# Will this change to a Trainium2 kernel pass its check?

The kernel runs 4 model parts in a row (deberta, fastc, griffin, zamba) on the 8 cores of one Trainium2 chip. It is written with Tile and Bass and kept as a source tree under src/, which a build step joins into one file. The check builds it, runs it in the instruction-level simulator with the race detector on, and compares the outputs with a reference. The source before the change passes.

## The change

~~~diff
--- a/src/common/consts.py
+++ b/src/common/consts.py
@@ -12,7 +12,8 @@
             t[c, EDGE + i] = 0 <= 96 * c - 4 + i < 768
     return t
 class Consts:
-    def __init__(self, nc, arena):
+    def __init__(self, nc, arena, pid):
+        self.pid = pid
         put = lambda name, shape, dtype=BF16: arena.place(CONSTS, name, shape, dtype)
         flip = np.eye(P, dtype=np.float32)
         eye, anti = nc.inline_tensor(flip, name="eye_c"), nc.inline_tensor(flip[::-1].copy(), name="anti_c")
@@ -40,6 +41,5 @@
         nc.gpsimd.memset(self.root[:], -0.5)
         self.table = put("table", [P, TABLE], F32)
         core = nc.inline_tensor(core_table(), name="core_c")
-        self.pid = nc.partition_id()
         nc.sync.dma_start(out=self.table[:], in_=core[bass.ds(self.pid, 1), :].partition_broadcast(P))
 
--- a/src/schedule.py
+++ b/src/schedule.py
@@ -24,16 +24,13 @@
     dram = lambda name, shape: g.nc.dram_tensor(name, shape, BF16)
     g.y_all = [dram("y0_all", [8, OWN, 768]), dram("y1_all", [8, OWN, 512]), dram("y2_all", [512, 8, 128]), dram("y3_all", [256, 8, 256])]
 def run(g):
+    pid = g.nc.partition_id()
     place(g)
     de_load.first(g)
-    g.c = Consts(g.nc, g.arena)
-    g.loads |= za_plan.loads(g.ins, g.c.pid)
+    g.c = Consts(g.nc, g.arena, pid)
+    g.loads |= za_plan.loads(g.ins, pid)
     de_load.slots(g)
     de_load.run(g)
-    fc_load.clear(g)
-    gr_load.clear(g)
-    fc_load.run(g)
-    gr_load.run(g)
     deberta(g)
     fastc(g)
     griffin(g)
@@ -41,6 +38,10 @@
 def deberta(g):
     d = g.deberta
     de_project.run(g)
+    fc_load.clear(g)
+    gr_load.clear(g)
+    fc_load.run(g)
+    gr_load.run(g)
     with Exchange(g.tc, [d.mixr[:]]) as x:
         de_attend.run(g)
         x.scatter(0, recut(d.mixt[:, 0:ROWS], [d.mixt[:].ap[0], [OWN, 8], [1, ROWS]]), "R p S a -> S p R a")
~~~

## Review

The change moves partition_id ahead of place and moves fc_load and gr_load clears and runs after de_project.run. This read asks what src/schedule.py places and in which order the stages run.

~~~text
$ cat -n src/schedule.py | sed -n '1,80p'
1	from concourse import mybir
2	from src.common import stream, tables
3	from src.common.arena import BF16, WORK, recut
4	from src.common.consts import Consts
5	from src.common.exchange import Exchange
6	from src.deberta import attend as de_attend, ffn as de_ffn, load as de_load, mix as de_mix, plan as de_plan, project as de_project
7	from src.deberta.config import HALO, OWN, ROWS
8	from src.fastc import attend as fc_attend, close as fc_close, conv as fc_conv, half as fc_half, load as fc_load, plan as fc_plan, project as fc_project
9	from src.griffin import enter as gr_enter, load as gr_load, mlp as gr_mlp, plan as gr_plan, recur as gr_recur, rows as gr_rows
10	from src.griffin.config import CHUNKS, MAIN, TAIL_AT
11	from src.zamba import close as za_close, enter as za_enter, load as za_load, mix as za_mix, plan as za_plan
12	ACT = mybir.ActivationFunctionType
13	def place(g):
14	    g.loads = de_plan.loads(g.ins) | fc_plan.loads(g.ins) | gr_plan.loads(g.ins)
15	    shift = lambda plan, by: {n: (at + by, *rest) for n, (at, *rest) in plan.items()}
16	    fc_at = max(de_plan.END, za_plan.END)
17	    gr_at = fc_at + fc_plan.END
18	    work = gr_at + gr_plan.END
19	    lay = lambda name, consts, at, plan: g.arena.lay(name, shift(consts, at) | shift(plan, work), WORK)
20	    g.deberta = lay("de", de_plan.CONSTS, 0, de_plan.WORK)
21	    g.fastc = lay("fc", fc_plan.CONSTS, fc_at, fc_plan.WORK)
22	    g.griffin = lay("gr", gr_plan.CONSTS, gr_at, gr_plan.WORK)
23	    g.zamba = lay("za", za_plan.CONSTS, 0, za_plan.WORK)
24	    dram = lambda name, shape: g.nc.dram_tensor(name, shape, BF16)
25	    g.y_all = [dram("y0_all", [8, OWN, 768]), dram("y1_all", [8, OWN, 512]), dram("y2_all", [512, 8, 128]), dram("y3_all", [256, 8, 256])]
26	def run(g):
27	    place(g)
28	    de_load.first(g)
29	    g.c = Consts(g.nc, g.arena)
30	    g.loads |= za_plan.loads(g.ins, g.c.pid)
31	    de_load.slots(g)
32	    de_load.run(g)
33	    fc_load.clear(g)
34	    gr_load.clear(g)
35	    fc_load.run(g)
36	    gr_load.run(g)
37	    deberta(g)
38	    fastc(g)
39	    griffin(g)
40	    zamba(g)
41	def deberta(g):
42	    d = g.deberta
43	    de_project.run(g)
44	    with Exchange(g.tc, [d.mixr[:]]) as x:
45	        de_attend.run(g)
46	        x.scatter(0, recut(d.mixt[:, 0:ROWS], [d.mixt[:].ap[0], [OWN, 8], [1, ROWS]]), "R p S a -> S p R a")
47	    tables.fetch(g, ACT.Gelu_apprx_tanh)
48	    de_mix.run(g)
49	    stream.feed(g, 5, 11, 1)
50	    fc_load.prepare(g)
51	    de_ffn.run(g)
52	    stream.feed(g, 12, 14)
53	    tables.fetch(g, ACT.Silu)
54	def fastc(g):
55	    d, f = g.deberta, g.fastc
56	    fc_half.run(g, 1)
57	    tables.fetch(g, ACT.Exp)
58	    za_load.run(g)
59	    with Exchange(g.tc, [f.kts[:], f.vs[0:OWN, :, :]]) as x:
60	        fc_project.keys(g)
61	        x.gather(0, f.own[:].rearrange("p k t -> p (k t)"), "R p f -> S p R f")
62	        x.gather(1, f.v[HALO : HALO + OWN, :], "R p f -> S p R f")
63	    fc_project.queries(g)
64	    with Exchange(g.tc, [g.y_all[0][:, :, :]]) as x:
65	        fc_attend.run(g)
66	        x.gather(0, d.y[HALO : HALO + OWN, :], "R p f -> S R p f")
67	    stream.feed(g, 15, 23, 2)
68	    tables.fetch(g, ACT.Sigmoid)
69	    fc_conv.run(g)
70	    stream.feed(g, 24, 25)
71	    fc_half.run(g, 2)
72	    stream.feed(g, 26, 26)
73	def griffin(g):
74	    f, r, sp = g.fastc, g.griffin, g.nc.sync
75	    for t in (r.u, r.tail_u):
76	        g.nc.gpsimd.memset(t[:, 0:3], 0.0)
77	    with Exchange(g.tc, [r.h[:]]) as x:
78	        fc_close.run(g)
79	        gr_enter.scale(g)
80	        x.gather(0, r.own[:].rearrange("p k t -> p (k t)"), "R p f -> S p R f")
~~~

The placement gives de at 0, fc behind it and gr behind fc, with work areas shared. This read asks what fc_load.clear, run and prepare write, on which engines, and under which guards.

~~~text
$ cat -n src/fastc/load.py | sed -n '1,70p'
1	import concourse.bass as bass
2	from src.common import stream, vectors
3	from src.common.arena import P
4	from src.common.consts import LANES
5	from src.fastc.config import HALO, KC, OWN, ROWS, TAPS
6	from src.fastc.plan import COLS, FLAT, NCOLS, TAP
7	def run(g):
8	    f, own = g.fastc, g.c.pid * OWN
9	    w = lambda n: g.ins["fastc_" + n]
10	    items = [(f.rows[at : at + w(n).shape[0] // P, :], w(n)[:].rearrange("(k p) -> k p", p=P)) for n, at in COLS.items()]
11	    items += [(f.rows[TAP : TAP + TAPS * KC, :], w("taps")[:, :].rearrange("j (k p) -> (j k) p", p=P))]
12	    items += [(f.flat[LANES[lane] : LANES[lane] + 1, :], w(n)[:].unsqueeze(0)) for n, lane in FLAT.items()]
13	    items += [(f.wide[:, i, :], w(n)[:].unsqueeze(0).partition_broadcast(P)) for i, n in enumerate(("g_out", "b_out"))]
14	    for first, n, at in (((own + 764) % 768, HALO, 0), (own, OWN, HALO), ((own + OWN) % 768, HALO, HALO + OWN)):
15	        items += [(f.turn[at : at + n, i, :], w(name)[bass.ds(first, n), :]) for i, name in enumerate(("cos", "sin"))]
16	    stream.bring(g, "fc_small", g.sem.small[8], g.nc.sync, items)
17	def prepare(g):
18	    nc, f = g.nc, g.fastc
19	    turned, (listed, tapped), doubled = g.sem.pe[0], g.sem.dve[:2], g.sem.act[0]
20	    done = {
21	        (turned, 1): [f.rows[:], g.c.eye[:]],
22	        (listed, 1): [f.cols[:], *g.arena.held(6)],
23	        (tapped, TAPS * KC + 1): [f.taps[:], f.cols[:], f.turn[:]],
24	        (doubled, 1): [f.flat[:], g.c.twice[:]],
25	    }
26	    with g.tc.tile_critical(name="fc_prepare", done=done):
27	        nc.scalar.mul(f.flat[:], f.flat[:], g.c.twice[:]).then_inc(doubled, 1)
28	        vectors.turn(g, f.rows, f.cols, NCOLS, 6, (turned, 1), listed)
29	        nc.vector.tensor_scalar(f.turn[:, 2:4, :], f.turn[:, 0:2, :], 0.125, None, vectors.MULT).then_inc(tapped, 1)
30	        nc.vector.wait_ge(listed, 1)
31	        for j in range(TAPS):
32	            for k in range(KC):
33	                at = TAP + j * KC + k
34	                nc.vector.tensor_scalar(f.taps[:, j, k, :], g.c.eye[:], f.cols[:, at : at + 1], None, vectors.MULT).then_inc(tapped, 1)
35	def clear(g):
36	    f = g.fastc
37	    for t in (f.qz[:], f.u[:, :, 0:HALO], f.u[:, :, HALO + ROWS :], f.vs[OWN:P, :, :], f.pt[OWN:P, :, :, :], f.flat[:]):
38	        g.nc.gpsimd.memset(t, 0.0)
~~~

The placement read did not show what the loads write. This read asks the same of gr_load.clear and gr_load.run.

~~~text
$ cat -n src/griffin/load.py | sed -n '1,70p'
1	from concourse import mybir
2	from src.common import stream, vectors
3	from src.common.arena import P
4	from src.griffin.config import CHUNKS, KI, MAIN, SIDE_BY_SIDE, TAIL, TAIL_AT, TAPS
5	from src.griffin.plan import B_I, B_R, B_U, B_Y, G_M, NCOLS, RATE, RATE0, TAIL_COLS, TAP, W_GATE, W_IN
6	ACT, ALU = mybir.ActivationFunctionType, mybir.AluOpType
7	def clear(g):
8	    r = g.griffin
9	    for t in (r.rows, r.flat, r.w_in_tail, r.w_gate_tail):
10	        g.nc.gpsimd.memset(t[:], 0.0)
11	def run(g):
12	    r, items = g.griffin, []
13	    w = lambda n: g.ins["griffin_" + n]
14	    for at, n in ((B_Y, "b_y"), (B_U, "b_u"), (B_R, "b_r"), (B_I, "b_i"), (RATE, "rate")):
15	        v = w(n)[:].unsqueeze(0)
16	        items += [(r.rows[at : at + 1, 0:MAIN], v[:, 0:MAIN]), (r.rows[at + TAIL_COLS : at + TAIL_COLS + 1, TAIL_AT], v[:, MAIN:])]
17	    items += [(r.rows[RATE0 : RATE0 + 1, 0:TAIL], w("rate")[MAIN : MAIN + TAIL].unsqueeze(0))]
18	    items += [(r.rows[TAP : TAP + TAPS, 0:MAIN], w("taps")[:, 0:MAIN]), (r.rows[TAP + TAIL_COLS : TAP + TAIL_COLS + TAPS, TAIL_AT], w("taps")[:, MAIN:])]
19	    items += [(r.rows[G_M : G_M + 8, :], w("g_m")[:].rearrange("(k p) -> k p", p=P))]
20	    items += [(r.gain[:], w("g_a")[:].rearrange("(h p k) -> p h k", h=2, k=KI))]
21	    for i, n in enumerate(("b_y", "b_u", "b_r", "b_i")):
22	        at = i // 2 * SIDE_BY_SIDE + i % 2 * TAIL_AT.start
23	        items += [(r.flat[0:1, at : at + TAIL], w(n)[MAIN : MAIN + TAIL].unsqueeze(0))]
24	    items += [(r.flat[0:1, 2 * SIDE_BY_SIDE :], w("b_o")[:].unsqueeze(0))]
25	    stream.bring(g, "gr_small", g.sem.small[2], g.nc.sync, items)
26	def prepare(g):
27	    nc, r = g.nc, g.griffin
28	    dve, act = nc.vector, nc.scalar
29	    turned = g.sem.pe[0]
30	    listed, tapped, halved, scaled, joined, gathered = g.sem.dve[:6]
31	    softened = g.sem.act[0]
32	    w_in, w_gate = stream.slot(g, W_IN), stream.slot(g, W_GATE)
33	    done = {
34	        (turned, 1): [r.rows[:], g.c.eye[:]],
35	        (listed, 1): [r.cols[:], *g.arena.held(6)],
36	        (softened, 3): [r.cols[:]],
37	        (tapped, 2 * TAPS): [r.taps[:], r.tail_taps[:]],
38	        (halved, 2): [r.half[:], r.decay[:]],
39	        (scaled, 2 * KI): [],
40	        (joined, 2 * KI): [w_in[:], r.cols[:], r.gain[:]],
41	        (gathered, 4): [r.w_in_tail[:], r.w_gate_tail[:], w_gate[:], w_in[:]],
42	    }
43	    with g.tc.tile_critical(name="gr_prepare", done=done):
44	        vectors.turn(g, r.rows, r.cols, NCOLS, 6, (turned, 1), listed)
45	        act.wait_ge(listed, 1)
46	        for i, at in enumerate((RATE, RATE + TAIL_COLS, RATE0)):
47	            act.activation(r.decay[:, i : i + 1], r.cols[:, at : at + 1], ACT.Softplus).then_inc(softened, 1)
48	        dve.wait_ge(listed, 1)
49	        dve.tensor_scalar(r.half[:], r.cols[:, B_R : B_R + 2], 0.5, None, ALU.mult).then_inc(halved, 1)
50	        for j in range(TAPS):
51	            at = TAP + j
52	            dve.tensor_scalar(r.taps[:, j, :], g.c.eye[:], r.cols[:, at : at + 1], None, ALU.mult).then_inc(tapped, 1)
53	            at += TAIL_COLS
54	            dve.tensor_scalar(r.tail_taps[TAIL_AT, j, :], g.c.eye[TAIL_AT, TAIL_AT], r.cols[TAIL_AT, at : at + 1], None, ALU.mult).then_inc(tapped, 1)
55	        part = lambda i, h, k: w_in[:, ((2 * i + h) * KI + k) * 160 : ((2 * i + h) * KI + k + 1) * 160]
56	        gain = lambda h, k: r.gain[:, h, k : k + 1]
57	        for n, (i, k) in enumerate((i, k) for i in range(2) for k in range(KI)):
58	            dve.tensor_scalar(part(i, 0, k), part(i, 0, k), gain(0, k), None, ALU.mult).then_inc(scaled, 1)
59	            dve.wait_ge(scaled, n + 1)
60	            dve.scalar_tensor_tensor(part(i, 0, k), part(i, 1, k), gain(1, k), part(i, 0, k), ALU.mult, ALU.add).then_inc(joined, 1)
61	        dve.wait_ge(joined, 2 * KI)
62	        for i, to in enumerate((slice(0, TAIL), TAIL_AT)):
63	            for out, w, n, at in ((r.w_in_tail, w_in, KI, 2 * i * KI), (r.w_gate_tail, w_gate, CHUNKS, i * CHUNKS)):
64	                tails = w[:, at * 160 : (at + n) * 160].rearrange("p (k n) -> p k n", k=n)
65	                dve.tensor_copy(out[:, :, to], tails[:, :, MAIN : MAIN + TAIL]).then_inc(gathered, 1)
66	        dve.wait_ge(softened, 3)
67	        dve.tensor_scalar(r.decay[:], r.decay[:], -4.0, None, ALU.mult).then_inc(halved, 1)
~~~

The order of the stages is known from src/schedule.py. This read asks what de_load.first, slots and run do and in which order they use the queues.

~~~text
$ cat -n src/deberta/load.py | sed -n '1,80p'
1	import concourse.bass as bass
2	from src.common import stream
3	from src.common.arena import P, recut
4	from src.deberta.config import D, E, FC, HALO, KC, OWN
5	from src.deberta.plan import B_A, B_DOWN, B_O, B_UP, G_A, W_DOWN, W_O, W_QKV, W_UP
6	def first(g):
7	    d = g.deberta
8	    for i in range(3):
9	        view = g.ins["deberta_x"][i * 2 * P : (i + 1) * 2 * P, :].rearrange("(i p) f -> p i f", p=P)
10	        stream.bring(g, f"de_x{i}", g.sem.small[4 + i], g.nc.sync, [((d.x0, d.x1, d.x2)[i][:], view)])
11	    stream.feed(g, W_QKV, W_QKV)
12	def run(g):
13	    nc, ins, d = g.nc, g.ins, g.deberta
14	    w = lambda n: ins["deberta_" + n]
15	    odd, own = g.c.pid % 2, g.c.pid * OWN
16	    rows = [(d.rows[i : i + 1, at : at + E], w("b_" + n)[bass.ds(first, E)].unsqueeze(0)) for i, n in enumerate("qkv") for at, first in ((0, odd * P), (E, E))]
17	    rows += [(d.rows[at : at + k, :], w(n)[:].rearrange("(k p) -> k p", p=P)) for at, n, k in ((G_A, "g_a", KC), (B_A, "b_a", KC), (B_UP, "b_up", FC))]
18	    stream.bring(g, "de_rows", g.sem.small[0], nc.sync, rows)
19	    stream.bring(g, "de_far", g.sem.small[1], nc.sync, [(d.far_a[:], hankel(g, d.far_a, odd * 2, 0)), (d.far_b[:], hankel(g, d.far_b, 1, 384 - 384 * odd))])
20	    for t in (d.ka[E:P, :], d.kb[0:E, :], d.mixt[:], d.flat[:]):
21	        nc.gpsimd.memset(t, 0.0)
22	    stream.feed(g, W_O, W_UP + 2)
23	    items = [(d.xr[at : at + n, :], w("x")[bass.ds(first, n), :]) for first, n, at in (((own + 764) % 768, HALO, 0), (own, OWN, HALO), ((own + OWN) % 768, HALO, HALO + OWN))]
24	    items += [(d.flat[lane : lane + 1, :], w(n)[:].unsqueeze(0)) for n, lane in (("b_o", B_O), ("b_down", B_DOWN))]
25	    items += [(d.wide[:, i, :], w(n)[:].unsqueeze(0).partition_broadcast(P)) for i, n in enumerate(("g_a", "b_a", "g_m", "b_m"))]
26	    stream.bring(g, "de_small", g.sem.small[7], nc.sync, items)
27	def hankel(g, out, row, first):
28	    far = g.ins["deberta_pos_bias"]
29	    view = far[row : row + 1, bass.ds(first, P)] if isinstance(row, int) else far[bass.ds(row, 1), bass.ds(first, P)]
30	    return recut(view, [[1, P], [1, out.shape[1]]])
31	def slots(g):
32	    d = g.deberta
33	    d.w_qkv, d.w_o = stream.slot(g, W_QKV), stream.slot(g, W_O)
34	    d.w_up, d.w_down = ([stream.slot(g, n + i) for i in range(3)] for n in (W_UP, W_DOWN))
~~~

This read asks what stream.feed and its slots keep as counts and semaphores.

~~~text
$ cat -n src/common/stream.py | sed -n '1,80p'
1	from types import SimpleNamespace
2	from src.common.arena import BF16, P, WEIGHTS, recut
3	UNIT = 2048
4	TURNS = 8
5	PLACES = (
6	    (0, 2, ()), (2, 3, ()), (5, 3, ()), (8, 3, ()), (11, 3, ()), (14, 3, ()),
7	    (17, 3, ()), (20, 3, ()), (23, 2, ()), (25, 2, ()), (0, 2, (0,)), (2, 2, (1,)),
8	    (4, 3, (1, 2)), (7, 3, (2, 3)), (10, 1, (3,)), (11, 2, (4,)), (13, 2, (4, 5)), (15, 2, (5,)),
9	    (17, 2, (6,)), (19, 2, (6, 7)), (21, 2, (7,)), (23, 3, (8, 9)), (0, 3, (10, 11)), (3, 3, (11, 12)),
10	    (6, 2, (12, 13)), (8, 2, (13,)), (10, 2, (14, 15)), (12, 4, (15, 16, 17)), (16, 4, (17, 18, 19)), (20, 2, (19, 20)),
11	    (22, 2, (20, 21)),
12	)
13	def ring(nc, tc, arena):
14	    put = lambda n, first, units: arena.put(f"load{n}", [P, units * UNIT], BF16, WEIGHTS[0] + first * UNIT * 2)
15	    return SimpleNamespace(
16	        slots=[put(n, first, units) for n, (first, units, _) in enumerate(PLACES)],
17	        landed=[tc.alloc_semaphore(f"landed{i}") for i in range(TURNS)],
18	        freed=[tc.alloc_semaphore(f"freed{i}") for i in range(TURNS)],
19	        calm=tc.alloc_semaphore("calm"),
20	    )
21	def slot(g, n):
22	    return g.ring.slots[n]
23	def feed(g, first, last, calm=0):
24	    for n in range(first, last + 1):
25	        load(g, n, g.loads[n], calm)
26	def free(g, n, reader):
27	    reader.then_inc(g.ring.freed[n % TURNS], 1)
28	def hold(g, calm):
29	    sem = g.sem.small[0]
30	    with g.tc.tile_critical(name=f"hold{calm}", done={(sem, 1): []}):
31	        g.nc.sync.wait_ge(g.ring.calm, calm)
32	        g.nc.sync.sem_inc(sem, 1)
33	def arrived(g, first):
34	    first.then_inc(g.ring.calm, 1)
35	def load(g, n, pieces, calm):
36	    sp, tensor = g.nc.sync, slot(g, n)
37	    landed = g.ring.landed[n % TURNS]
38	    with g.tc.tile_critical(name=f"load{n}", done={(landed, 16 * len(pieces)): [tensor[:]]}):
39	        if calm:
40	            sp.wait_ge(g.ring.calm, calm)
41	        for m in PLACES[n][2]:
42	            sp.wait_ge(g.ring.freed[m % TURNS], m // TURNS + 1)
43	        for first, view, *rest in pieces:
44	            lane, step = (*rest, 0)[:2] if rest else (0, view.shape[-1])
45	            lanes, runs = view.shape[0], [[step, view.shape[1]]] if len(view.shape) == 3 else []
46	            if runs and not step:
47	                lanes, runs = lanes * view.shape[1], []
48	            out = tensor[lane : lane + lanes, first : first + 1]
49	            sp.dma_start(out=recut(out, [out.ap[0], *runs, [1, view.shape[-1]]]), in_=view).then_inc(landed, 16)
50	def rows(w, lo, hi):
51	    return w[lo * P : hi * P, :].rearrange("(k p) n -> p k n", p=P)
52	def cols(w, at, n):
53	    return w[:, at : at + n].rearrange("(k p) n -> p k n", p=P)
54	def rows_inner(w):
55	    return w[:, :].rearrange("(p k) n -> p k n", p=P)
56	def bring(g, name, sem, queue, items):
57	    done = {(sem, 16 * len(items)): list({out.tensor.name: g.arena.whole(out) for out, _ in items}.values())}
58	    with g.tc.tile_critical(name=name, done=done):
59	        for out, view in items:
60	            queue.dma_start(out=out, in_=view).then_inc(sem, 16)
~~~

This read asks what de_project.run issues, which now stands ahead of the clears and loads of fc and gr.

~~~text
$ cat -n src/deberta/project.py | sed -n '1,80p'
1	import concourse.bass as bass
2	from concourse import mybir
3	from src.common import clock, vectors
4	from src.common.arena import BF16, P
5	from src.deberta.config import D, E, KC
6	from src.deberta.plan import B_K, B_Q, COLS
7	Q, K, V = range(3)
8	ACT, ALU = mybir.ActivationFunctionType, mybir.AluOpType
9	def run(g):
10	    nc, d, arena = g.nc, g.deberta, g.arena
11	    turned, projected = g.sem.pe[:2]
12	    laid_a, keyed = g.sem.act[:2]
13	    laid_d, queried, listed, packed_d = g.sem.dve[:4]
14	    packed = g.sem.pool[0]
15	    done = {
16	        (turned, 7): [d.x0[:], d.x1[:], d.x2[:], d.rows[:], g.c.eye[:]],
17	        (laid_a, 3): [d.xt[:], *arena.held(4)],
18	        (laid_d, 3): [d.xt[:], *arena.held(5)],
19	        (packed, 4): [d.w[:], d.w_qkv[:]],
20	        (packed_d, 2): [d.w[:], d.w_qkv[:]],
21	        (projected, 4): [d.xt[:], d.w[:], g.c.ones[:]],
22	        (listed, 1): [d.cols[:], *arena.held(6)],
23	        (queried, 3): [d.qt[:], d.qb[:], d.cols[:], *arena.held(0, 2)],
24	        (keyed, 4): [d.ka[:], d.kb[:], d.cols[:], *arena.held(1, 3)],
25	    }
26	    with g.tc.tile_critical(name="de_project", done=done):
27	        pack(g, nc.gpsimd, Q, packed)
28	        pack(g, nc.gpsimd, V, packed)
29	        clock.keep(g, 0, 12)
30	        for i in range(6):
31	            turn_x(g, i, turned, laid_a, laid_d)
32	        pack(g, nc.vector, K, packed_d)
33	        for j in range(2):
34	            project(g, j, (packed, packed_d), laid_a, laid_d, projected)
35	            if j == 0:
36	                vectors.turn(g, d.rows, d.cols, COLS, 6, (turned, 7), listed)
37	            finish(g, j, listed, projected, queried, keyed)
38	        nc.vector.wait_ge(queried, 2)
39	        nc.vector.tensor_copy(d.qb[:], d.qt[:, bass.ds(g.c.pid % 2 * 384, 384)]).then_inc(queried, 1)
40	def pack(g, engine, n, packed):
41	    d = g.deberta
42	    w = d.w_qkv[:, n * 1152 : (n + 1) * 1152].rearrange("p (k m) -> p k m", k=KC)
43	    engine.tensor_copy(d.w[:, n, :, 0:E], w[:, :, bass.ds(g.c.pid % 2 * P, E)]).then_inc(packed, 1)
44	    engine.tensor_copy(d.w[:, n, :, E:P], w[:, :, E:P]).then_inc(packed, 1)
45	def turn_x(g, i, turned, laid_a, laid_d):
46	    nc, d = g.nc, g.deberta
47	    bank = g.arena.bank(4 + i % 2, BF16)[:, 0:D].rearrange("p (k t) -> p k t", k=KC)
48	    laid, engine, copy = (laid_d, nc.vector, nc.vector.tensor_copy) if i % 2 else (laid_a, nc.scalar, nc.scalar.copy)
49	    if i >= 2:
50	        nc.tensor.wait_ge(laid, i // 2)
51	    for k in range(KC):
52	        last = nc.tensor.transpose(bank[:, k, :], (d.x0, d.x1, d.x2)[i // 2][:, i % 2, :].rearrange("p (f k) -> p k f", k=KC)[:, k, :], g.c.eye[:])
53	    last.then_inc(turned, 1)
54	    engine.wait_ge(turned, i + 1)
55	    copy(d.xt[:, :, i * P : (i + 1) * P], bank).then_inc(laid, 1)
56	def project(g, j, packed, laid_a, laid_d, projected):
57	    pe, d = g.nc.tensor, g.deberta
58	    pe.wait_ge(laid_a, 2 + j)
59	    pe.wait_ge(laid_d, 1 + 2 * j)
60	    for n in range(2):
61	        pe.wait_ge(packed[n], 2)
62	        for k in range(KC):
63	            last = pe.matmul(g.arena.bank(2 * j + n)[:, 0:384], lhsT=d.w[:, n, k, :], rhs=d.xt[:, k, j * 384 : j * 384 + 384], start=k == 0, stop=k == KC - 1)
64	        last.then_inc(projected, 1)
65	def finish(g, j, listed, projected, queried, keyed):
66	    nc, d, half = g.nc, g.deberta, slice(j * 384, j * 384 + 384)
67	    for engine in (nc.vector, nc.scalar):
68	        engine.wait_ge(listed, 1)
69	    nc.vector.wait_ge(projected, 2 * j + 1)
70	    nc.vector.tensor_scalar(d.qt[:, half], g.arena.bank(2 * j)[:, 0:384], d.cols[:, B_Q : B_Q + 1], 0.125, ALU.add, ALU.mult).then_inc(queried, 1)
71	    nc.scalar.wait_ge(projected, 2 * j + 2)
72	    for k, lanes in ((d.ka, slice(0, E)), (d.kb, slice(E, P))):
73	        nc.scalar.activation(k[lanes, half], g.arena.bank(2 * j + 1)[lanes, 0:384], ACT.Identity, bias=d.cols[lanes, B_K : B_K + 1]).then_inc(keyed, 1)
~~~

Hazards now named: first, fc and gr tiles sharing bytes with deberta tiles; second, counts on sem.small[8] and sem.small[2]; third, gpsimd and sync order around de_project; fourth, the early partition_id. de_project waits on its own counts in the lines read. This read asks where the deberta tiles lie.

~~~text
$ cat -n src/deberta/plan.py | sed -n '1,80p'
1	from src.common.arena import BF16, F32, P
2	from src.common.stream import cols, rows, rows_inner
3	from src.deberta.config import D, E, FC, KC, ROWS, T
4	B_O, B_DOWN = 0, 1
5	B_Q, B_K, B_V, G_A, B_A, B_UP = 0, 1, 2, 3, 9, 15
6	COLS = 39
7	W_QKV, W_O, W_UP, W_DOWN = 0, 1, 2, 5
8	NEXT = 8
9	CONSTS = {
10	    "rows": (0, [40, P], BF16),
11	    "cols": (256, [P, 40], F32),
12	    "far_a": (416, [P, 1408], BF16),
13	    "far_b": (3232, [P, 1024], BF16),
14	    "flat": (5280, [P, D], BF16),
15	    "wide": (6816, [P, 4, D], BF16),
16	    "xr": (12960, [ROWS, D], BF16),
17	}
18	END = 14496
19	WORK = {
20	    "x0": (0, [P, 2, D], BF16),
21	    "x1": (3072, [P, 2, D], BF16),
22	    "x2": (6144, [P, 2, D], BF16),
23	    "pt": (0, [P, 2, 6, 384], BF16),
24	    "xt": (9216, [P, KC, T], BF16),
25	    "hid": (9216, [P, FC, ROWS], BF16),
26	    "hi": (14208, [ROWS, D], BF16),
27	    "lo": (15744, [ROWS, D], BF16),
28	    "w": (18432, [P, 3, KC, P], BF16),
29	    "res": (18432, [ROWS, D], F32),
30	    "qt": (23040, [P, T], BF16),
31	    "qb": (24576, [P, 384], BF16),
32	    "cen": (23040, [ROWS, D], BF16),
33	    "ka": (25344, [P, T], BF16),
34	    "x1t": (25344, [P, KC, ROWS], BF16),
35	    "v": (26880, [P, 6, P], BF16),
36	    "y": (26880, [ROWS, D], BF16),
37	    "p": (37024, [P, 3, T], BF16),
38	    "diag": (31488, [P, 2, P], BF16),
39	    "stat": (32000, [P, 9, 4], F32),
40	    "mixt": (32160, [P, 776], BF16),
41	    "mixr": (33728, [P, 8, ROWS], BF16),
42	    "bn": (35392, [ROWS, 2, 6], F32),
43	    "mv": (35456, [ROWS, 4], F32),
44	    "kb": (35488, [P, T], BF16),
45	}
46	def loads(ins):
47	    w = lambda n: ins["deberta_w_" + n]
48	    out = {W_QKV: [(n * 1152, rows_inner(w(c))) for n, c in enumerate("qkv")]}
49	    heads = w("o")[:, :].rearrange("(i h e) n -> e i h n", i=4, h=3)
50	    out[W_O] = [(j * D, heads[:, :, h, :], lane, 2 * D) for j in range(2) for h, lane in ((2 * j, 0), (1, E))]
51	    for i in range(3):
52	        out[W_UP + i] = [(0, cols(w("up"), 1024 * i, 1024))]
53	        out[W_DOWN + i] = [(0, rows(w("down"), 8 * i, 8 * i + 8))]
54	    return out
~~~

The sharing of bytes is open. This read asks where the fastc tiles that clear and run write are placed.

~~~text
$ cat -n src/fastc/plan.py | sed -n '1,80p'
1	from src.common.arena import BF16, F32, P
2	from src.common.stream import cols, rows
3	from src.fastc.config import D, F, FC, HEADS, KC, OWN, ROWS, T, TAPS
4	COLS = {n: KC * i for i, n in enumerate(("g_f1", "b_f1", "g_a", "b_a", "g_c", "b_c", "g_dw", "b_dw", "g_f2", "b_f2"))}
5	TAP = 10 * KC
6	COLS |= {"b_f1up": TAP + TAPS * KC, "b_f2up": TAP + TAPS * KC + FC, "b_pw1": TAP + TAPS * KC + 2 * FC}
7	NCOLS = COLS["b_pw1"] + 2 * KC
8	FLAT = {n: i for i, n in enumerate(("b_f1down", "b_q", "b_k", "b_v", "b_f2down", "b_o", "b_pw2"))}
9	F1_UP, F1_DOWN, W_QKV, W_MID, W_PW2, F2_UP, F2_DOWN = 8, 10, 12, 13, 14, 15, 17
10	NEXT = 19
11	CONSTS = {
12	    "rows": (0, [P, P], BF16),
13	    "cols": (256, [P, NCOLS], F32),
14	    "flat": (736, [P, D], BF16),
15	    "wide": (1760, [P, 2, D], BF16),
16	    "turn": (3808, [ROWS, 4, 32], BF16),
17	    "taps": (4096, [P, TAPS, KC, P], BF16),
18	}
19	END = 13312
20	WORK = {
21	    "cen": (0, [ROWS, D], BF16),
22	    "ht": (1024, [P, KC, ROWS], BF16),
23	    "hid": (1856, [P, FC, ROWS], BF16),
24	    "bn": (5184, [ROWS, 1, 6], F32),
25	    "mv": (5216, [ROWS, 4], F32),
26	    "qk": (5248, [ROWS, 2, D], BF16),
27	    "by": (7296, [ROWS, 2, D], F32),
28	    "qz": (41632, [P, HEADS, ROWS], BF16),
29	    "own": (13056, [P, KC, OWN], BF16),
30	    "v": (13824, [ROWS, D], BF16),
31	    "kts": (14848, [P, 8, KC * OWN], BF16),
32	    "vs": (43296, [P, 8, D], BF16),
33	    "p": (29184, [ROWS, 3, T], BF16),
34	    "diag": (33792, [ROWS, 2, ROWS], BF16),
35	    "pt": (51488, [P, 2, 8, ROWS], BF16),
36	    "stat": (37536, [ROWS, HEADS, 4], F32),
37	    "mixt": (37664, [P, KC, ROWS], BF16),
38	    "gate": (38496, [P, KC, ROWS], F32),
39	    "u": (54816, [P, KC, ROWS + 8], BF16),
40	    "u2": (11392, [P, KC, ROWS], BF16),
41	    "t": (7296, [ROWS, D], F32),
42	    "y": (55712, [ROWS, D], BF16),
43	}
44	def loads(ins):
45	    w = lambda n: ins["fastc_w_" + n]
46	    out = {}
47	    for n, up, down in ((1, F1_UP, F1_DOWN), (2, F2_UP, F2_DOWN)):
48	        for i in range(2):
49	            out[up + i] = [(0, cols(w(f"f{n}up"), 1024 * i, 1024))]
50	            out[down + i] = [(0, rows(w(f"f{n}down"), 8 * i, 8 * i + 8))]
51	    out[W_QKV] = [(n * KC * D, rows(w(c), 0, KC)) for n, c in enumerate("qkv")]
52	    out[W_MID] = [(0, rows(w("pw1"), 0, KC)), (KC * 2 * D, rows(w("o"), 0, KC))]
53	    out[W_PW2] = [(0, rows(w("pw2"), 0, KC))]
54	    return out
~~~

The sharing of bytes is open for griffin as well. This read asks where rows, flat, w_in_tail, w_gate_tail and gain of griffin are placed.

~~~text
$ cat -n src/griffin/plan.py | sed -n '1,80p'
1	from src.common.arena import BF16, F32, P
2	from src.common.stream import rows
3	from src.griffin.config import CHUNKS, D, IN, KD, KF, KI, OWN, SIDE_BY_SIDE, T, TAIL, TAPS
4	B_Y, B_U, B_R, B_I, RATE, TAP = 0, 1, 2, 3, 4, 5
5	TAIL_COLS, RATE0 = 9, 18
6	G_M = 19
7	NCOLS = 27
8	W_IN, W_GATE, W_O, W_MLP, W_DOWN = 19, 20, 21, 23, 24
9	CONSTS = {
10	    "rows": (0, [P, P], BF16),
11	    "cols": (256, [P, NCOLS], F32),
12	    "half": (384, [P, 2], F32),
13	    "decay": (416, [P, 3], F32),
14	    "gain": (448, [P, 2, KI], BF16),
15	    "flat": (480, [P, 2 * SIDE_BY_SIDE + D], BF16),
16	    "taps": (2944, [P, TAPS, P], BF16),
17	    "tail_taps": (3968, [SIDE_BY_SIDE, TAPS, TAIL], BF16),
18	    "w_in_tail": (4288, [P, KI, SIDE_BY_SIDE], BF16),
19	    "w_gate_tail": (5120, [P, CHUNKS, SIDE_BY_SIDE], BF16),
20	}
21	END = 7200
22	WORK = {
23	    "hs": (0, [104, IN], BF16),
24	    "own": (1024, [P, KI, 96], BF16),
25	    "ss": (1792, [104, 4], F32),
26	    "x": (1856, [OWN, IN], BF16),
27	    "mixr": (2880, [P, CHUNKS, OWN], BF16),
28	    "sq2": (4160, [OWN, 2, IN], F32),
29	    "xh": (8256, [OWN, 2, D], BF16),
30	    "ht": (12352, [P, KD, OWN], BF16),
31	    "xt": (13376, [P, KD, OWN], BF16),
32	    "h": (14848, [P, 8, KI * 96], BF16),
33	    "act": (14848, [P, 2, 256], BF16),
34	    "hid0": (15872, [P, KF, 256], BF16),
35	    "hid1": (17408, [P, KF, 256], BF16),
36	    "us": (20992, [P, CHUNKS, T], BF16),
37	    "hs2": (20992, [P, 8, KD * OWN], BF16),
38	    "side": (31232, [P, T], BF16),
39	    "tail_side": (32256, [SIDE_BY_SIDE, T], BF16),
40	    "u": (33280, [P, 3 + T], BF16),
41	    "tail_u": (34336, [SIDE_BY_SIDE, 3 + T], BF16),
42	    "uc": (35392, [P, T], BF16),
43	    "tail_uc": (36416, [SIDE_BY_SIDE, T], BF16),
44	    "mix": (37440, [P, T], BF16),
45	    "tail_mix": (38464, [SIDE_BY_SIDE, T], BF16),
46	    "th": (39488, [SIDE_BY_SIDE, 2, 256], F32),
47	    "xts": (41632, [P, 8, OWN], BF16),
48	    "keep": (43296, [P, 2, T], F32),
49	    "gate": (47392, [P, 2, T], F32),
50	    "feed": (51488, [P, 2, T], F32),
51	    "part0": (43296, [P, KD, 256], BF16),
52	    "part1": (47392, [P, KD, 256], BF16),
53	    "parts0": (51488, [P, 8, 256], BF16),
54	    "parts1": (55584, [P, 8, 256], BF16),
55	    "yt0": (59680, [P, 256], BF16),
56	    "yt1": (60192, [P, 256], BF16),
57	    "y0": (42656, [P, 2, P], BF16),
58	    "y1": (27648, [P, 2, P], BF16),
59	}
60	def loads(ins):
61	    w = lambda n: ins["griffin_w_" + n]
62	    out = {W_IN: [], W_GATE: []}
63	    for i, n in enumerate("yu"):
64	        halves = w(n)[:, :].rearrange("(h p k) n -> h p (k n)", h=2, p=P)
65	        out[W_IN] += [((2 * i + h) * KI * 160, halves[h]) for h in range(2)]
66	    for i, n in enumerate("ri"):
67	        out[W_GATE] += by_chunks(w(n), 160, 0, CHUNKS, i * CHUNKS * 160)
68	    for h in range(2):
69	        out[W_O + h] = by_chunks(w("o"), D, 5 * h, 5, 0)
70	    out[W_MLP] = [(i * 8 * 384, rows(w("m" + n), 0, 8)) for i, n in enumerate(("gate", "up"))]
71	    out[W_DOWN] = [(0, rows(w("mdown"), 0, KF))]
72	    return out
73	def by_chunks(matrix, n, first, count, at):
74	    m = matrix[:, :].rearrange("(c q k) n -> c q (k n)", c=8, k=CHUNKS)[:, :, first * n : (first + count) * n]
75	    return [(at, m[:, 0:12, :], 0), (at, m[:, 12:16, :], 96)]
~~~

Deberta work tiles end at 37024 + 3*768*2 = 41632, where f.qz begins. The counts on sem.small are open. This grep asks who uses sem.small over the whole of src, with which index.

~~~text
$ grep -rnE 'small\b|alloc_semaphore|\.pid\b|partition_id' src
src/griffin/rows.py:9:    g.nc.sync.dma_start(out=g.griffin.x[:], in_=y1[bass.ds(g.c.pid * OWN, OWN), :])
src/griffin/load.py:25:    stream.bring(g, "gr_small", g.sem.small[2], g.nc.sync, items)
src/deberta/project.py:39:        nc.vector.tensor_copy(d.qb[:], d.qt[:, bass.ds(g.c.pid % 2 * 384, 384)]).then_inc(queried, 1)
src/deberta/project.py:43:    engine.tensor_copy(d.w[:, n, :, 0:E], w[:, :, bass.ds(g.c.pid % 2 * P, E)]).then_inc(packed, 1)
src/deberta/attend.py:98:    out = d.mixt[lanes, 4 + 384 * m : 388 + 384 * m] if m < 2 else d.mixt[lanes, bass.ds(g.c.pid % 2 * 384 + 4, 384)]
src/deberta/load.py:10:        stream.bring(g, f"de_x{i}", g.sem.small[4 + i], g.nc.sync, [((d.x0, d.x1, d.x2)[i][:], view)])
src/deberta/load.py:15:    odd, own = g.c.pid % 2, g.c.pid * OWN
src/deberta/load.py:18:    stream.bring(g, "de_rows", g.sem.small[0], nc.sync, rows)
src/deberta/load.py:19:    stream.bring(g, "de_far", g.sem.small[1], nc.sync, [(d.far_a[:], hankel(g, d.far_a, odd * 2, 0)), (d.far_b[:], hankel(g, d.far_b, 1, 384 - 384 * odd))])
src/deberta/load.py:26:    stream.bring(g, "de_small", g.sem.small[7], nc.sync, items)
src/schedule.py:30:    g.loads |= za_plan.loads(g.ins, g.c.pid)
src/common/stream.py:17:        landed=[tc.alloc_semaphore(f"landed{i}") for i in range(TURNS)],
src/common/stream.py:18:        freed=[tc.alloc_semaphore(f"freed{i}") for i in range(TURNS)],
src/common/stream.py:19:        calm=tc.alloc_semaphore("calm"),
src/common/stream.py:29:    sem = g.sem.small[0]
src/common/consts.py:43:        self.pid = nc.partition_id()
src/common/consts.py:44:        nc.sync.dma_start(out=self.table[:], in_=core[bass.ds(self.pid, 1), :].partition_broadcast(P))
src/common/sems.py:7:            setattr(self, engine, [tc.alloc_semaphore(f"{engine}{i}") for i in range(count)])
src/common/sems.py:8:        self.small = [tc.alloc_semaphore(f"small{i}") for i in range(9)]
src/common/sems.py:9:        self.norm = SimpleNamespace(**{name: tc.alloc_semaphore(name) for name in NORM})
src/fastc/load.py:8:    f, own = g.fastc, g.c.pid * OWN
src/fastc/load.py:16:    stream.bring(g, "fc_small", g.sem.small[8], g.nc.sync, items)
src/zamba/close.py:9:    g.nc.sync.dma_start(out=g.zamba.x[:], in_=y2[:, :, bass.ds(g.c.pid % 4 * COLS, COLS)])
src/zamba/load.py:11:    z, pid = g.zamba, g.c.pid
src/zamba/load.py:22:    stream.bring(g, "za_small", g.sem.small[3], g.nc.sync, items)
src/zamba/load.py:76:                src = cols[:, :, bass.ds(g.c.pid // 4 * P + (512 + 256 * e), P)]
~~~

The grep shows fc_small on small[8] and gr_small on small[2], each index at one bring. The za constants share offset 0 with deberta's constants by src/schedule.py lines 20 and 23. This read asks for za_plan.END, which enters the maximum that gives fc_at and, through it, the start of the work area.

~~~text
$ cat -n src/zamba/plan.py | sed -n '1,80p'
1	import concourse.bass as bass
2	from src.common.arena import BF16, F32, P
3	from src.common.stream import rows
4	from src.zamba.config import BLOCKS, COLS, HEADS, K, T, TAPS, V
5	G_A, G_O, TAP = 0, 16, 20
6	U_COLS = 1024
7	NCOLS = TAP + TAPS * BLOCKS
8	W_Z, W_U, W_O = 25, 27, 29
9	NEXT = 31
10	CONSTS = {
11	    "rows": (0, [64, P], BF16),
12	    "cols": (256, [P, NCOLS], F32),
13	    "skip": (448, [P, HEADS], BF16),
14	    "head": (480, [HEADS, 2], BF16),
15	    "rate": (512, [HEADS, 2], F32),
16	    "raw_dt": (544, [P, 2 * K, HEADS], BF16),
17	    "w_dt": (672, [P, K, HEADS], BF16),
18	    "tri": (736, [P, P], F32),
19	    "ones": (1248, [P, P], F32),
20	    "sel": (1760, [HEADS, HEADS, P], F32),
21	    "one": (3808, [HEADS, T], F32),
22	    "taps": (4832, [P, BLOCKS, TAPS, P], BF16),
23	}
24	END = 10976
25	WORK = {
26	    "scale": (0, [P, T], F32),
27	    "sq": (1024, [P, T], F32),
28	    "sums": (2048, [P, 2], F32),
29	    "all_sums": (2080, [P, 8, 2], F32),
30	    "root": (2144, [P, 2], F32),
31	    "diag": (2176, [P, 2, P], F32),
32	    "dt": (3200, [HEADS, 2, T], F32),
33	    "step": (5248, [HEADS, T], F32),
34	    "by": (6272, [P, 2, 2, HEADS], F32),
35	    "link": (6336, [P, T + 128], F32),
36	    "fade": (7872, [P, HEADS, T + 128], F32),
37	    "w": (14016, [P, 2, T + 128], BF16),
38	    "v": (15552, [P, HEADS, 2, P], BF16),
39	    "m": (18944, [P, 2, T], F32),
40	    "sq2": (20992, [P, HEADS, T], BF16),
41	    "mg0": (23040, [P, T], BF16),
42	    "mg1": (23552, [P, T], BF16),
43	    "mg2": (24064, [P, T], BF16),
44	    "mg3": (24576, [P, T], BF16),
45	    "x": (25088, [P, 2, COLS], BF16),
46	    "y0": (26112, [P, COLS], BF16),
47	    "y1": (26624, [P, COLS], BF16),
48	    "sums2": (27136, [P, 2], F32),
49	    "all_sums2": (27168, [P, 8, 2], F32),
50	    "root2": (27232, [P, 2], F32),
51	    "h": (29184, [P, 8, T], BF16),
52	    "raw": (33280, [P, BLOCKS, 3 + T], BF16),
53	    "u": (36416, [P, BLOCKS, T], BF16),
54	    "gate": (39488, [P, HEADS, T], BF16),
55	    "out0": (43296, [P, 8, COLS], BF16),
56	    "out1": (47392, [P, 8, COLS], BF16),
57	    "outs0": (51488, [P, 8, COLS], BF16),
58	    "outs1": (55584, [P, 8, COLS], BF16),
59	}
60	def loads(ins, pid):
61	    w = lambda n: ins["zamba_w_" + n]
62	    out = {}
63	    for h in range(2):
64	        out[W_Z + h] = [(i * 4 * 512, rows(w("z"), i * K + 4 * h, i * K + 4 * h + 4)) for i in range(2)]
65	        out[W_U + h] = []
66	        for i in range(2):
67	            part = rows(w("u"), i * K + 4 * h, i * K + 4 * h + 4)
68	            first = i * 4 * U_COLS
69	            out[W_U + h] += [(first, part[:, :, bass.ds(pid * 512, 512)], 0, U_COLS), (first + 512, part[:, :, V:], 0, U_COLS)]
70	        out[W_O + h] = [(0, rows(w("o"), 2 * h, 2 * h + 2))]
71	    return out
~~~

za END 10976 is below de END 14496, so work is 14496 + 13312 + 7200. This read asks where PE stands in de_mix, which must meet the calm count before loads 5 to 11.

~~~text
$ cat -n src/deberta/mix.py | sed -n '1,60p'
1	from src.common import clock, norms, stream
2	from src.deberta.config import D, EPS, KC, ROWS
3	from src.deberta.plan import B_A, B_O, G_A, W_O
4	LEFT, RIGHT = slice(0, 512), slice(512, 768)
5	def sums(g):
6	    return g.arena.bank(0)[0:ROWS, :], g.arena.bank(1)[0:ROWS, 0:256]
7	def run(g):
8	    nc, d, arena = g.nc, g.deberta, g.arena
9	    summed, s = g.sem.pe[0], g.sem.norm
10	    left, right = sums(g)
11	    done = {
12	        (summed, 2): [d.mixr[:], d.w_o[:], d.flat[:], d.xr[:], g.c.pick[:]],
13	        (s.tallied, 4): [d.bn[:]],
14	        (s.rooted, 1): [g.c.root[:]],
15	        (s.shifted, 1): [d.mv[:]],
16	        (s.centred_d, 1): arena.held(0),
17	        (s.centred_a, 1): arena.held(0),
18	        (s.flipped, 2): [d.cen[:], g.c.eye[:], g.c.ones[:], *arena.held(6)],
19	        (s.fed_d, 4): [d.x1t[:], d.cols[:], *arena.held(4)],
20	        (s.fed_a, 2): [d.x1t[:], *arena.held(5)],
21	    }
22	    with g.tc.tile_critical(name="de_mix", done=done):
23	        add_up(g, (left, right), summed)
24	        norms.moments(g, 0, ((left, (summed, 1)), (right, (summed, 2))), d.bn, d.mv, EPS)
25	        norms.centre(g, 0, (("dve", left, d.cen[:, LEFT]), ("act", right, d.cen[:, RIGHT])), d.mv)
26	        clock.keep(g, 6, 7)
27	        parts = ((range(0, 4), 4, (s.centred_d, 1), "dve"), (range(4, 6), 5, (s.centred_a, 1), "act"))
28	        norms.flip(g, 0, d.cen[:], parts, d.x1t, d.cols[:, G_A : G_A + KC], d.cols[:, B_A : B_A + KC])
29	def add_up(g, outs, summed):
30	    pe, d = g.nc.tensor, g.deberta
31	    for out, cols in zip(outs, (LEFT, RIGHT)):
32	        pe.matmul(out, lhsT=g.c.eye[0:ROWS, 0:ROWS], rhs=d.xr[:, cols], start=True, stop=False)
33	    bias = lambda out, cols: pe.matmul(out, lhsT=g.c.pick[:, B_O, 0:ROWS], rhs=d.flat[:, cols], start=False, stop=cols is RIGHT)
34	    bias(outs[0], LEFT)
35	    clock.keep(g, 6, 24)
36	    for out, cols in zip(outs, (LEFT, RIGHT)):
37	        for r in range(8):
38	            last = pe.matmul(out, lhsT=d.mixr[:, r, :], rhs=d.w_o[:, r * D + cols.start : r * D + cols.stop], start=False, stop=cols is LEFT and r == 7)
39	            if cols is LEFT and r == 0:
40	                stream.arrived(g, last)
41	        if cols is LEFT:
42	            last.then_inc(summed, 1)
43	    stream.free(g, W_O, last)
44	    bias(outs[1], RIGHT).then_inc(summed, 1)
~~~

The listing shows that de_mix makes the calm increment at line 40 and names no fc or gr tile, and src/schedule.py lines 48 and 49 trace loads 5 to 11 behind it. This check is to show whether the changed order builds, runs without a race and gives the reference values.

## Verdict

1. The change takes partition_id before place and issues the fc and gr memsets and loads behind de_project.
2. Memory: the cleared fc work tiles start at 41632, and deberta's p ends at 37024 + 3*768*2 = 41632. The fc and gr constants lie behind max(14496, 10976). The moved writes share no bytes with live deberta tiles.
3. Clear before load, and load before fc_prepare: src/schedule.py still traces them in that order; bring lists whole tiles.
4. Counts: the src grep showed small[8] and small[2] in one bring each. Ring counts keep their order.
5. Pool: the packs now precede the memsets. de_project's PE waits for packed, not for the memsets.
6. SP: fc_small waits for the memset of f.flat, behind Pool's packs. These need load 0, fed earlier in de_load.first. Loads 5 to 11 wait for calm 1, set in de_mix.py's PE work, which reads no fc or gr tile. No cycle.
7. The early id: its holders receive the same value; its register handling remains open and is weighed as low.
8. The weightiest risk is a blocked SP or Pool order, likely closed by step 6.

Forecast: passes.

## The check

~~~text
tile_stack_deberta_fastc_griffin_zamba.py: 42 modules, 2266 lines
Relative error of output 0 in the simulator: 3.128e-03
Relative error of output 1 in the simulator: 4.646e-03
Relative error of output 2 in the simulator: 7.461e-03
Relative error of output 3 in the simulator: 8.662e-03
1 passed
~~~

## What the pass rests on

The check passed, with relative errors from 3.128e-03 to 8.662e-03. The moved group keeps gr_load.clear ahead of gr_load.run. This try asks whether the loaded griffin rows and flat survive only by that traced order.

The memsets cover all of r.rows and r.flat, into which the gr_small section then loads the biases, rates, taps and g_m. With the clear traced last, Pool's memsets should wait for the loads and then zero the loaded bytes, so gr_prepare turns zeros into the columns, likely with no race. Griffin then has zero taps and zero g_m, and its output should differ from the reference.

~~~diff
--- a/src/schedule.py
+++ b/src/schedule.py
@@ -39,9 +39,9 @@
     d = g.deberta
     de_project.run(g)
     fc_load.clear(g)
-    gr_load.clear(g)
     fc_load.run(g)
     gr_load.run(g)
+    gr_load.clear(g)
     with Exchange(g.tc, [d.mixr[:]]) as x:
         de_attend.run(g)
         x.scatter(0, recut(d.mixt[:, 0:ROWS], [d.mixt[:].ap[0], [OWN, 8], [1, ROWS]]), "R p S a -> S p R a")
~~~

Wrong values are likely: the build and the race detector should accept the kernel, outputs 0 and 1 should stay within tolerance, and output 2, griffin's, should fail the comparison with a large relative error.

~~~text
tile_stack_deberta_fastc_griffin_zamba.py: 42 modules, 2266 lines
Relative error of output 0 in the simulator: 3.128e-03
Relative error of output 1 in the simulator: 4.646e-03
Relative error of output 2 in the simulator: 8.256e-01
Relative error of output 3 in the simulator: 8.993e-01
E   AssertionError: relative error 8.255516e-01 > 2e-2 in output 2
E   assert 0.8255515646013869 < 0.02
1 failed
~~~

## Why

In src/schedule.py the change moves four calls behind de_project.run and keeps their mutual order, so gr_load.clear is still traced ahead of gr_load.run. The gpsimd memsets cover griffin's tiles rows and flat, and the gr_small section on nc.sync loads values into both. The changed kernel passed. With only gr_load.clear moved after gr_load.run, output 2 failed at 8.256e-01, output 3 rose to 8.993e-01, and outputs 0 and 1 kept their errors. That run bears out the order for griffin's tiles together; it does not separate rows from flat. The runs do not isolate the fastc order, the semaphores small[8] and small[2], the Pool and SP order, or the earlier partition_id. In these runs griffin's output held with gr_load.clear traced before gr_load.run and failed with it traced after.

Read before the verdict: src/schedule.py:1-80, src/fastc/load.py:1-70, src/griffin/load.py:1-70, src/deberta/load.py:1-80, src/common/stream.py:1-80, src/deberta/project.py:1-80, src/deberta/plan.py:1-80, src/fastc/plan.py:1-80, src/griffin/plan.py:1-80, src/zamba/plan.py:1-80, src/deberta/mix.py:1-60.
